# Will this change to a Trainium2 kernel pass its check?

The kernel runs 3 model parts in a row (siglip, confl, internlm) on the 8 cores of one Trainium2 chip. It is written with Tile and Bass and kept as a source tree under src/, which a build step joins into one file. The check builds it, runs it in the instruction-level simulator with the race detector on, and compares the outputs with a reference. The source before the change passes.

## The change

~~~diff
--- a/src/common/plan.py
+++ b/src/common/plan.py
@@ -14,7 +14,7 @@
 def tables():
     yield chain(0, 2176, ("ident", [128, 128], BF), ("sel", [128, 2, 32], BF), ("gsum", [128, 128], F), ("selg", [4, 128], BF), ("perm", [128, 128], BF),
                 ("fold", [128, 32], F), ("ident32", [128, 128], F))
-    yield chain(2176, 11072, ("colS", [128, 18], BF), ("colC", [128, 96], BF), ("vecS", [128, 64], F), ("vecC", [128, 96], F), ("taps", [128, 15], F),
+    yield chain(2176, 11072, ("biasA", [128, 9], BF), ("gainA", [128, 9], F), ("colC", [128, 96], BF), ("vecS", [128, 64], F), ("vecC", [128, 96], F), ("taps", [128, 15], F),
                 ("brow", [4, 8, 288], BF), ("qkvb", [128, 6], F))
     yield chain(11072, 22528, ("xown", [128, 2, 288], F), ("xn0", [128, 288], BF), ("xn1", [128, 288], BF), ("tmp0", [128, 288], F), ("tmp1", [128, 288], F),
                 ("normO", [128, 2, 256], BF), ("hsend0", [128, 288], BF), ("hsend1", [128, 288], BF), ("st", [128, 2, 6], F),
--- a/src/common/sems.py
+++ b/src/common/sems.py
@@ -3,7 +3,7 @@
 con_pool con_dve col_act fin fin1 fin2 res_in vec_in2 vec_in3 n1_dve n1_pe n1_evd n1_act qk_pe qk_dve qk_act v_pe v_act v_dve res_pe res_act
 vec_in cst_dve cst_pool vec_pe vec_dve rot_pe rot_dve rot_act tab_pe tab_dve tab_act
 glu_pe glu_act glu_dve cv_pe cv_dve cv_tr cv_act
-sent kt_pe kt_act il_pe il_dve il_act fold_dve il_fold fold_pe fold_w hand_pe y_dve""".split()
+sent kt_pe kt_act il_pe il_dve il_act fold_dve il_fold fold_pe fold_w fold_k hand_pe y_dve""".split()
 HALVES = ["own_pe", "own_dve"]
 REMOTE = ["gat0", "gat1", "sct00", "sct01", "sct10", "sct11", "conv", "yout0", "yout1", "last", "free"]
 class Sems:
--- a/src/schedule.py
+++ b/src/schedule.py
@@ -22,7 +22,6 @@
     vectors.load(nc.scalar, vs, a["rowS"], s.vec_in)
     splan.load(nc, a, stream, ins)
     consts.make(nc, a, s)
-    entry.residual_load(nc, a, s, ins, nc.scalar.partition_id())
     splan.load_rest(nc, a, stream, ins)
     pid = nc.sync.partition_id()
     cplan.load(nc, a, stream, ins, pid)
@@ -35,7 +34,9 @@
     ps, loaded = a.f32(7, vs.w), (s.vec_in, 16 * len(vs.loads))
     vectors.columns(nc, a, vs, a["rowS"], ps, loaded, s.vec_pe, slice(0, 18))
     nc.scalar.wait_ge(s.vec_pe, 1)
-    nc.scalar.copy(a["colS"][:, :], ps[:, 0:18]).then_inc(s.col_act, 1)
+    nc.scalar.copy(a["biasA"][:, :], ps[:, 0:9])
+    nc.scalar.copy(a["gainA"][:, :], ps[:, 9:18]).then_inc(s.col_act, 1)
+    entry.residual_load(nc, a, s, ins, nc.scalar.partition_id())
     nc.tensor.wait_ge(s.col_act, 1)
     vectors.columns(nc, a, vs, a["rowS"], ps, loaded, s.vec_pe, slice(18, None))
 def later_loads(nc, a, s, stream, ins):
@@ -56,6 +57,7 @@
         vectors.keep(nc, a.f32(7, vs.w), a["vecS"][:, 0 : vs.w], (s.vec_pe, 2), s.vec_dve)
         for eng in (nc.scalar, nc.vector, nc.tensor):
             eng.wait_ge(s.vec_dve, 1)
+    nc.vector.wait_ge(s.col_act, 1)
     siglip.start(nc, a, s, stream, S("b_q"), finish)
     siglip.mixes(nc, a, s, stream)
     nc.tensor.wait_ge(s.at_x, 4)
--- a/src/siglip/layer.py
+++ b/src/siglip/layer.py
@@ -5,22 +5,25 @@
 ACT = mybir.ActivationFunctionType
 def start(nc, a, s, stream, rows, finish):
     qkv.fold(nc, a, s, stream)
-    entry.residual(nc, a, s)
     for pair in range(2):
         for j in range(2):
             entry.statistics(nc, a, 2 * pair + j, stream.at(plan.X0 + 2 * pair + j))
         entry.normalize(nc, a, s, pair)
         if pair == 0:
-            qkv.scale(nc, a, s)
+            qkv.scale(nc, a, s, 0)
         for j in range(2):
             entry.turn(nc, a, s, 2 * pair + j)
             entry.keep(nc, a, s, 2 * pair + j)
         if pair == 0:
+            qkv.scale_k(nc, a, s)
             finish()
             qkv.biases(nc, a, s, rows)
+        else:
+            qkv.scale(nc, a, s, 2)
         qkv.keys(nc, a, s, pair)
     qkv.keep(nc, a, s)
     qkv.values(nc, a, s)
+    entry.residual(nc, a, s)
 def mixes(nc, a, s, stream):
     q = lambda hd, t: a["qT"][0:DH, hd, t * 128 : t * 128 + 128]
     k = lambda hd: a["kT"][0:DH, hd, :]
@@ -33,6 +36,7 @@
     exchange.credit(nc, s, s.free, *(a[n][:] for n in ("recv0", "recv1", "hall0", "hall1")))
     nc.gpsimd.wait_ge(s.free, exchange.ARRIVE)
     nc.vector.wait_ge(s.res_act, 2)
+    nc.tensor.wait_ge(s.res_act, 2)
     vectors.spread(nc, a, (4, 7), a["brow"][:, 2:4, :], a["normS"], (stream.at(plan.GM), stream.at(plan.BM)), (s.tab_pe, 0), (s.tab_act, 0))
     nc.tensor.wait_ge(s.tab_act, 2)
     nc.vector.wait_ge(s.tab_act, 2)
--- a/src/siglip/qkv.py
+++ b/src/siglip/qkv.py
@@ -5,7 +5,7 @@
 ACT = mybir.ActivationFunctionType
 BANKS = (4, 7, 5, 6)
 def fold(nc, a, s, stream):
-    t, w, ps, bias = nc.tensor, a["sw_qkv"], a.f32(4, 6), a["colS"][:, 0:9]
+    t, w, ps, bias = nc.tensor, a["sw_qkv"], a.f32(4, 6), a["biasA"]
     t.wait_ge(s.col_act, 1)
     for i in range(3):
         t.wait_ge(*stream.at(plan.WQ + i))
@@ -14,12 +14,16 @@
             for c in range(K):
                 x = t.matmul(out, w[:, i, c, hd * DH : hd * DH + DH], bias[:, c : c + 1], start=c == 0, stop=c == K - 1, skip_group_check=True)
         x.then_inc(s.fold_pe, 1)
-def scale(nc, a, s):
-    w, gain = a["sw_qkv"], a["colS"][:, 9:18]
-    nc.vector.wait_ge(s.col_act, 1)
-    for i in range(3):
-        nc.vector.wait_ge(s.fold_pe, i + 1)
-        nc.vector.tensor_tensor(w[:, i, :, :], w[:, i, :, :], gain.unsqueeze(2).broadcast_to([128, K, QKV]), ALU.mult).then_inc(s.fold_w, 1)
+def scale(nc, a, s, i):
+    w = a["sw_qkv"][:, i, :, :]
+    nc.vector.wait_ge(s.fold_pe, i + 1)
+    nc.vector.tensor_tensor(w, w, a["gainA"][:, :].unsqueeze(2).broadcast_to([128, K, QKV]), ALU.mult).then_inc(s.fold_w, 1)
+def scale_k(nc, a, s):
+    nc.scalar.wait_ge(s.fold_pe, 2)
+    for c in range(K):
+        w = a["sw_qkv"][:, 1, c, :]
+        x = nc.scalar.activation(w, w, ACT.Copy, scale=a["gainA"][:, c : c + 1])
+    x.then_inc(s.fold_k, 1)
 def biases(nc, a, s, rows):
     nc.vector.wait_ge(s.fold_pe, 3)
     nc.vector.tensor_tensor(a["qkvb"][0:DH, :], a.f32(4, 6)[0:DH, :], rows[0:DH, 0:6], ALU.add).then_inc(s.fold_dve, 1)
@@ -29,10 +33,9 @@
     t.wait_ge(s.n1_evd, 2 * h + 2)
     if not h:
         t.wait_ge(s.fold_dve, 1)
-        t.wait_ge(s.res_act, 2)
     for g in range(4):
         i, hd = g // 2, g % 2
-        t.wait_ge(s.fold_w, i + 1)
+        t.wait_ge(*((s.fold_w, 1), (s.fold_k, 1))[i])
         ps = a.f32(BANKS[g])[0:DH, h * 256 : h * 256 + 256]
         for c in range(K):
             x = t.matmul(ps, w[:, i, c, hd * DH : hd * DH + DH], h1[:, c, h * 256 : h * 256 + 256], start=c == 0, stop=c == K - 1, skip_group_check=True)
@@ -49,7 +52,7 @@
             nc.vector.tensor_scalar(a["qT"][0:DH, hd, :], ps, b, SCALE, ALU.add, ALU.mult).then_inc(s.qk_dve, 1)
 def values(nc, a, s):
     t, h1, w = nc.tensor, a["h1"], a["sw_qkv"]
-    t.wait_ge(s.fold_w, 3)
+    t.wait_ge(s.fold_w, 2)
     for u in range(4):
         ps = a.f32(u, QKV)
         for c in range(K):
~~~

## Review

The diff moves the residual, splits the gain scaling between vector and scalar engines, and replaces colS with biasA and gainA. What does siglip/layer.py order around start and mixes?

~~~text
$ cat -n src/siglip/layer.py | sed -n '1,63p'
1	from concourse import mybir
2	from src.common import attention, exchange, mlp, own, vectors
3	from src.siglip import entry, plan, qkv
4	from src.siglip.config import D, DH, EPS, FF, K, W
5	ACT = mybir.ActivationFunctionType
6	def start(nc, a, s, stream, rows, finish):
7	    qkv.fold(nc, a, s, stream)
8	    entry.residual(nc, a, s)
9	    for pair in range(2):
10	        for j in range(2):
11	            entry.statistics(nc, a, 2 * pair + j, stream.at(plan.X0 + 2 * pair + j))
12	        entry.normalize(nc, a, s, pair)
13	        if pair == 0:
14	            qkv.scale(nc, a, s)
15	        for j in range(2):
16	            entry.turn(nc, a, s, 2 * pair + j)
17	            entry.keep(nc, a, s, 2 * pair + j)
18	        if pair == 0:
19	            finish()
20	            qkv.biases(nc, a, s, rows)
21	        qkv.keys(nc, a, s, pair)
22	    qkv.keep(nc, a, s)
23	    qkv.values(nc, a, s)
24	def mixes(nc, a, s, stream):
25	    q = lambda hd, t: a["qT"][0:DH, hd, t * 128 : t * 128 + 128]
26	    k = lambda hd: a["kT"][0:DH, hd, :]
27	    v = lambda c, hd: a["V"][:, c, hd * DH : hd * DH + DH]
28	    mix = lambda hd, h: a["mixT"][0:DH, hd, h * 256 : h * 256 + 256]
29	    bias = lambda hd: a["qkvb"][0:DH, 4 + hd : 5 + hd]
30	    for sem in (s.qk_dve, s.qk_act, s.v_act, s.v_dve):
31	        nc.tensor.wait_ge(sem, 2)
32	    nc.gpsimd.wait_ge(s.v_pe, 4)
33	    exchange.credit(nc, s, s.free, *(a[n][:] for n in ("recv0", "recv1", "hall0", "hall1")))
34	    nc.gpsimd.wait_ge(s.free, exchange.ARRIVE)
35	    nc.vector.wait_ge(s.res_act, 2)
36	    vectors.spread(nc, a, (4, 7), a["brow"][:, 2:4, :], a["normS"], (stream.at(plan.GM), stream.at(plan.BM)), (s.tab_pe, 0), (s.tab_act, 0))
37	    nc.tensor.wait_ge(s.tab_act, 2)
38	    nc.vector.wait_ge(s.tab_act, 2)
39	    hooks = {5: lambda: project(nc, a, s, stream, 0, {}), 8: lambda: collect(nc, a, s, stream, 0)}
40	    attention.run(nc, a, s, 0, q, k, v, mix, bias, DH, 0, hooks)
41	    project(nc, a, s, stream, 1, {0: lambda: settle(nc, a, s, 0), "last": lambda: own.launch(nc, a, s, 0, 0, W)})
42	    collect(nc, a, s, stream, 1)
43	    settle(nc, a, s, 1)
44	    own.launch(nc, a, s, 1, 0, W)
45	def project(nc, a, s, stream, h, hooks):
46	    lhs = lambda m, u: a["mixT"][0:DH, m, h * 256 + u * 128 : h * 256 + u * 128 + 128]
47	    ready = [(s.at_x, 2 * h + 1), (s.at_x, 2 * h + 2)]
48	    mlp.down(nc, a, s, h, (6 * h, 3 * h, 3 * h), D, lhs, [DH, DH], a["sw_o"], ready, stream.at(plan.WO), True, hooks)
49	def settle(nc, a, s, h):
50	    own.average(nc, a, s, h, 0)
51	    own.normalize(nc, a, s, h, 0, W, EPS, a["normS"][:, 0, :], a["normS"][:, 1, :])
52	def up(nc, a, s, stream, h, bias, hooks):
53	    cols = a["sw_up"][:, :, 0:512].rearrange("p c (q m) -> p c m q", m=4)
54	    w = lambda c, m: cols[:, c, m, :] if m < 4 else a["sw_up"][:, c, 512:538]
55	    mlp.up(nc, a, s, h, 5 * h, K, w, FF, ACT.Gelu_apprx_tanh, lambda m: bias[0][:, m : m + 1] if m < 4 else bias[1][:, 0:1], 1, stream.at(plan.UP), hooks)
56	def down(nc, a, s, stream, h, hooks):
57	    lhs = lambda m, u: a[f"hid{h}"][0 : FF[m], m, u * 128 : u * 128 + 128]
58	    ready = [(s.up_act, 5 * h + m + 1) for m in range(5)]
59	    nc.tensor.wait_ge(*stream.at(plan.DOWN_T))
60	    mlp.down(nc, a, s, h, (12 + 6 * h, 6 + 6 * h, 6), D, lhs, FF, a["sw_down"], ready, stream.at(plan.DOWN), False, hooks)
61	def collect(nc, a, s, stream, h):
62	    own.total(nc, a, s, h, 0, W, a["brow"][:, 0, 0:W], stream.at(plan.BO))
63	    own.update(nc, a, s, h, 0, W)
~~~

The order in siglip.start is still to be set beside the code it calls. Which engine, wait and increment does each function in siglip/entry.py carry for residual, statistics, normalize, turn and keep?

~~~text
$ cat -n src/siglip/entry.py | sed -n '1,53p'
1	from concourse import bass, mybir
2	from src.common.rsqrt import rsqrt
3	from src.siglip import plan
4	from src.siglip.config import EPS, K, W
5	ALU = mybir.AluOpType
6	CUT = 5
7	def statistics(nc, a, t, loaded):
8	    v, x, st = nc.vector, a["xnat"][:, t, :], a["st1"][:, t, :, :]
9	    v.wait_ge(*loaded)
10	    for i in range(3):
11	        v.bn_stats(st[:, i, :], x[:, i * 384 : i * 384 + 384])
12	    v.drain()
13	    v.bn_aggr(a["mv1"][:, t, :], st)
14	def normalize(nc, a, s, pair):
15	    v, mv, nx = nc.vector, a["mv1"], a["nx1"][:, pair, :]
16	    v.drain()
17	    v.tensor_scalar(nx, mv[:, 2 * pair : 2 * pair + 2, 1], -1.0, -EPS, ALU.mult, ALU.add)
18	    r = rsqrt(v, nx, a["nw1"][:, pair, :, :])
19	    v.drain()
20	    for j in range(2):
21	        t = 2 * pair + j
22	        if pair:
23	            v.wait_ge(s.n1_pe, 2 * j + 2)
24	        v.tensor_scalar(a[f"xn1_{j}"][:, :], a["xnat"][:, t, :], mv[:, t, 0:1], r[:, j : j + 1], ALU.subtract, ALU.mult).then_inc(s.n1_dve, 1)
25	def turn(nc, a, s, t):
26	    p, xn = nc.tensor, a[f"xn1_{t % 2}"][:, :].rearrange("r (p c) -> r c p", c=K)
27	    p.wait_ge(s.n1_dve, t + 1)
28	    for first, last, b, sem in ((0, CUT, 0, s.n1_act), (CUT, K, 2, s.n1_evd)):
29	        if t > 1:
30	            p.wait_ge(sem, t - 1)
31	        for c in range(first, last):
32	            o = (c - first) * 128
33	            i = p.transpose(a.b16(b + t % 2)[:, o : o + 128], xn[:, c, :], a["ident"][:, :])
34	        i.then_inc(s.n1_pe, 1)
35	def keep(nc, a, s, t):
36	    out = a["h1"][:, :, t * 128 : t * 128 + 128]
37	    view = lambda b, n: a.b16(b + t % 2)[:, 0 : n * 128].rearrange("p (c t) -> p c t", c=n)
38	    nc.scalar.wait_ge(s.n1_pe, 2 * t + 1)
39	    nc.scalar.copy(out[:, 0:CUT, :], view(0, CUT)).then_inc(s.n1_act, 1)
40	    nc.vector.wait_ge(s.n1_pe, 2 * t + 2)
41	    nc.vector.tensor_copy(out[:, CUT:K, :], view(2, K - CUT)).then_inc(s.n1_evd, 1)
42	def residual_load(nc, a, s, ins, pid):
43	    for t in range(4):
44	        nc.scalar.dma_start(out=a["x64"][16 * t : 16 * t + 16, :], in_=ins["siglip_x"][bass.ds(pid * 16 + 128 * t, 16), :]).then_inc(s.res_in, 16)
45	def residual(nc, a, s):
46	    nc.tensor.wait_ge(s.res_in, 64)
47	    for h in range(2):
48	        ps, r = a.f32(5 + h, W), slice(32 * h, 32 * h + 32)
49	        for g in range(4):
50	            i = nc.tensor.matmul(ps[32 * g : 32 * g + 32, :], a["ident"][r, r], a["x64"][r, W * g : W * g + W], start=True, stop=True, skip_group_check=True)
51	        i.then_inc(s.res_pe, 1)
52	        nc.scalar.wait_ge(s.res_pe, h + 1)
53	        nc.scalar.copy(a["xown"][:, h, 0:W], ps).then_inc(s.res_act, 1)
~~~

The layer places residual last after the change. entry.py lines 45-53 show residual writing banks 5 and 6 by nc.tensor, waiting for res_in alone. Which banks, waits and readers stand in siglip/qkv.py for keys, keep and values?

~~~text
$ cat -n src/siglip/qkv.py | sed -n '1,60p'
1	from concourse import mybir
2	from src.siglip import plan
3	from src.siglip.config import DH, HEADS, K, QKV, SCALE
4	ALU = mybir.AluOpType
5	ACT = mybir.ActivationFunctionType
6	BANKS = (4, 7, 5, 6)
7	def fold(nc, a, s, stream):
8	    t, w, ps, bias = nc.tensor, a["sw_qkv"], a.f32(4, 6), a["colS"][:, 0:9]
9	    t.wait_ge(s.col_act, 1)
10	    for i in range(3):
11	        t.wait_ge(*stream.at(plan.WQ + i))
12	        for hd in range(HEADS):
13	            out = ps[0:DH, 2 * i + hd : 2 * i + hd + 1]
14	            for c in range(K):
15	                x = t.matmul(out, w[:, i, c, hd * DH : hd * DH + DH], bias[:, c : c + 1], start=c == 0, stop=c == K - 1, skip_group_check=True)
16	        x.then_inc(s.fold_pe, 1)
17	def scale(nc, a, s):
18	    w, gain = a["sw_qkv"], a["colS"][:, 9:18]
19	    nc.vector.wait_ge(s.col_act, 1)
20	    for i in range(3):
21	        nc.vector.wait_ge(s.fold_pe, i + 1)
22	        nc.vector.tensor_tensor(w[:, i, :, :], w[:, i, :, :], gain.unsqueeze(2).broadcast_to([128, K, QKV]), ALU.mult).then_inc(s.fold_w, 1)
23	def biases(nc, a, s, rows):
24	    nc.vector.wait_ge(s.fold_pe, 3)
25	    nc.vector.tensor_tensor(a["qkvb"][0:DH, :], a.f32(4, 6)[0:DH, :], rows[0:DH, 0:6], ALU.add).then_inc(s.fold_dve, 1)
26	def keys(nc, a, s, h):
27	    t, h1, w = nc.tensor, a["h1"], a["sw_qkv"]
28	    t.wait_ge(s.n1_act, 2 * h + 2)
29	    t.wait_ge(s.n1_evd, 2 * h + 2)
30	    if not h:
31	        t.wait_ge(s.fold_dve, 1)
32	        t.wait_ge(s.res_act, 2)
33	    for g in range(4):
34	        i, hd = g // 2, g % 2
35	        t.wait_ge(s.fold_w, i + 1)
36	        ps = a.f32(BANKS[g])[0:DH, h * 256 : h * 256 + 256]
37	        for c in range(K):
38	            x = t.matmul(ps, w[:, i, c, hd * DH : hd * DH + DH], h1[:, c, h * 256 : h * 256 + 256], start=c == 0, stop=c == K - 1, skip_group_check=True)
39	        x.then_inc(s.qk_pe, 1)
40	def keep(nc, a, s):
41	    for g in range(4):
42	        i, hd = g // 2, g % 2
43	        ps, b = a.f32(BANKS[g])[0:DH, :], a["qkvb"][0:DH, g : g + 1]
44	        if i:
45	            nc.scalar.wait_ge(s.qk_pe, 5 + g)
46	            nc.scalar.activation(a["kT"][0:DH, hd, :], ps, ACT.Identity, bias=b).then_inc(s.qk_act, 1)
47	        else:
48	            nc.vector.wait_ge(s.qk_pe, 5 + g)
49	            nc.vector.tensor_scalar(a["qT"][0:DH, hd, :], ps, b, SCALE, ALU.add, ALU.mult).then_inc(s.qk_dve, 1)
50	def values(nc, a, s):
51	    t, h1, w = nc.tensor, a["h1"], a["sw_qkv"]
52	    t.wait_ge(s.fold_w, 3)
53	    for u in range(4):
54	        ps = a.f32(u, QKV)
55	        for c in range(K):
56	            x = t.matmul(ps, h1[:, c, u * 128 : u * 128 + 128], w[:, 2, c, :], start=c == 0, stop=c == K - 1)
57	        x.then_inc(s.v_pe, 1)
58	        eng, sem = ((nc.scalar, s.v_act), (nc.vector, s.v_dve))[u % 2]
59	        eng.wait_ge(s.v_pe, u + 1)
60	        (eng.tensor_copy if u % 2 else eng.copy)(a["V"][:, u, 0:QKV], ps).then_inc(sem, 1)
~~~

qkv.py puts groups 2 and 3 of keys in banks 5 and 6 (line 6), read by nc.scalar in keep (lines 45-46); in values the tensor engine waits on fold_w alone. Open hazards: residual overwriting banks 5 and 6; late x64 loads; biasA and gainA placement; fold_w and fold_k counts; Copy scale in scale_k. Where does plan.py put x64, and does the 2176 to 11072 chain have room for biasA and gainA in place of colS?

~~~text
$ cat -n src/common/plan.py | sed -n '1,45p'
1	from concourse import mybir
2	BF, F = mybir.dt.bfloat16, mybir.dt.float32
3	SLAB = 208896
4	def chain(o, end, *items):
5	    out = {}
6	    for name, shape, dtype in items:
7	        n = 4 if dtype == F else 2
8	        for s in shape[1:]:
9	            n *= s
10	        out[name] = (o, shape, dtype)
11	        o += -(-n // 32) * 32
12	    assert o <= end, (items[0][0], o, end)
13	    return out
14	def tables():
15	    yield chain(0, 2176, ("ident", [128, 128], BF), ("sel", [128, 2, 32], BF), ("gsum", [128, 128], F), ("selg", [4, 128], BF), ("perm", [128, 128], BF),
16	                ("fold", [128, 32], F), ("ident32", [128, 128], F))
17	    yield chain(2176, 11072, ("colS", [128, 18], BF), ("colC", [128, 96], BF), ("vecS", [128, 64], F), ("vecC", [128, 96], F), ("taps", [128, 15], F),
18	                ("brow", [4, 8, 288], BF), ("qkvb", [128, 6], F))
19	    yield chain(11072, 22528, ("xown", [128, 2, 288], F), ("xn0", [128, 288], BF), ("xn1", [128, 288], BF), ("tmp0", [128, 288], F), ("tmp1", [128, 288], F),
20	                ("normO", [128, 2, 256], BF), ("hsend0", [128, 288], BF), ("hsend1", [128, 288], BF), ("st", [128, 2, 6], F),
21	                ("mv", [128, 2, 2], F), ("tot", [128, 2, 4], F), ("nw", [128, 2, 2, 4], F), ("y0_0", [128, 288], BF), ("y0_1", [128, 288], BF), ("y1_0", [128, 256], BF), ("y1_1", [128, 256], BF), ("y2", [128, 256], BF))
22	    yield chain(22528, 55296, ("hall0", [128, 8, 288], BF), ("hall1", [128, 8, 288], BF), ("part0", [128, 2, 1152], BF), ("part1", [128, 2, 1152], BF),
23	                ("recv0", [128, 2, 1152], BF), ("recv1", [128, 2, 1152], BF), ("hid0", [128, 5, 256], BF), ("hid1", [128, 5, 256], BF))
24	    yield chain(22528, 50176, ("h1", [128, 9, 512], BF), ("xnat", [128, 4, 1152], BF), ("xn1_0", [128, 1152], BF), ("xn1_1", [128, 1152], BF),
25	                ("st1", [128, 4, 3, 6], F), ("mv1", [128, 4, 2], F), ("nx1", [128, 2, 2], F), ("nw1", [128, 2, 2, 2], F), ("x64", [64, 1152], BF))
26	    yield chain(55296, 67776, ("qT", [128, 2, 512], BF), ("kT", [128, 2, 512], BF), ("V", [128, 4, 144], BF), ("P", [128, 3, 512], BF),
27	                ("PT", [128, 2, 512], BF), ("mixT", [128, 2, 512], BF), ("sm", [128, 4, 4], F))
28	    yield chain(67776, 86272, ("cs", [128, 2, 4, 32], BF), ("cexp", [128, 8, 128], BF), ("cosT", [128, 512], BF), ("sinT", [128, 512], BF), ("swap", [128, 128], BF),
29	                ("diag", [128, 15, 128], BF), ("uT", [128, 526], BF), ("qraw", [128, 512], BF), ("kraw", [128, 512], BF), ("vraw", [128, 2, 256], BF), ("rt", [128, 2, 256], F),
30	                ("sig", [128, 2, 256], F), ("cst", [128, 4, 6], F), ("cmv", [128, 4, 2], F), ("csq", [128, 2, 4], F), ("ctot", [128, 2, 4], F), ("cstall", [128, 8, 8], F), ("cn", [128, 4, 128], BF))
31	    yield chain(67776, 86272, ("hI", [128, 8, 128], BF), ("it1", [128, 384], F), ("it2", [128, 384], F), ("rot", [128, 384], F), ("vN", [128, 128], BF),
32	                ("snew", [128, 2], F), ("qb", [128, 256], BF), ("qI", [128, 128, 2], BF), ("sT", [128, 256], F), ("im", [128, 4], F), ("isum", [128, 8], F),
33	                ("iP", [128, 2, 128], F), ("iPb", [128, 2, 128], BF), ("idiag", [128, 2, 128], BF), ("iPT", [128, 128, 2], BF), ("mixI", [128, 256], BF))
34	    yield chain(77536, 86272, ("rowL", [4, 10, 256], BF))
35	    yield chain(94880, 128480, ("sw_qkv", [128, 3, 9, 144], BF), ("sw_o", [72, 2, 1152], BF), ("sw_up", [128, 9, 538], BF), ("sw_down", [128, 5, 1152], BF))
36	    yield chain(86272, 102656, ("vC0", [128, 64, 128], BF))
37	    yield chain(102656, 110848, ("iw_o", [128, 2, 2048], BF))
38	    yield chain(112096, 128480, ("vC1", [128, 64, 128], BF))
39	    yield chain(128480, 175584, ("cw_f1up", [128, 8, 512], BF), ("cw_f1down", [128, 4, 1024], BF), ("cw_qkv", [128, 3, 8, 128], BF), ("cw_o", [128, 1, 1024], BF),
40	                ("cw_pw1", [128, 2, 8, 128], BF), ("cw_pw2", [128, 1, 1024], BF), ("cw_f2up", [128, 8, 512], BF), ("cw_f2down", [128, 4, 1024], BF))
41	    yield chain(128480, 144864, ("iw_qkv", [128, 16, 512], BF))
42	    yield chain(175584, SLAB, ("kTc", [128, 128, 128], BF), ("ics", [128, 2, 64], BF))
43	    yield chain(55296, 67776, ("rowS", [1, 5632], BF))
44	    yield chain(191968, 208352, ("rowT", [1, 1920], BF))
45	    yield chain(86272, 94880, ("normS", [128, 2, 288], BF), ("normL", [128, 8, 256], BF))
~~~

Residual and keys share banks 5 and 6; plan.py leaves room for the new tiles, and lays x64 over the recv1 range. How is the kernel wrapped for Tile, and are its semaphore orders the sole orders?

~~~text
$ cat -n src/schedule.py | sed -n '80,159p'
80	    down1(0, {0: lambda: go(1, 1, 0), "last": lambda: out(1, 1)})
81	    up1(1, {2: lambda: got(0, 2, "b_f1down", 0.5)})
82	    down1(1, {0: lambda: go(0, 2, 1), "last": lambda: out(0, 2)})
83	    cqkv.project(nc, a, s, stream, 0, 3, (26, 6), C1, lambda: got(1, 2, "b_f1down", 0.5))
84	    go(1, 2, 1)
85	    out(1, 2)
86	    cqkv.rotate(nc, a, s, 0)
87	    warm(nc, a, 16, 4)
88	    cqkv.project(nc, a, s, stream, 1, 3, (26, 6), C1)
89	    warm(nc, a, 8, 4)
90	    cqkv.rotate(nc, a, s, 1)
91	    nc.gpsimd.wait_ge(s.gat[1], 48)
92	    for h in range(2):
93	        outputs.send(nc, s, full[0], a[f"y0_{h}"][:, :], h, s.yout0)
94	    attn.run(nc, a, s, stream, 8, 4, (32, 26, 6), lambda h: got(h, 3, "b_o", 1.0), lambda h: go(h, 3, 2), lambda h: out(h, 3))
95	    key(1)
96	    key(2)
97	    nc.tensor.wait_ge(s.dn_act, 30)
98	    nc.tensor.wait_ge(s.dn_dve, 10)
99	    for h in range(2):
100	        conv.glu(nc, a, s, stream, h, 4, C1)
101	    nc.tensor.wait_ge(s.kt_act, 6)
102	    iqkv.fold(nc, a, s, stream, C("ilm_g0"), 0)
103	    conv.taps(nc, a, s)
104	    iqkv.fold(nc, a, s, stream, C("ilm_g1"), 1)
105	    warm(nc, a, 16, 2)
106	    conv.norm(nc, a, s, C1)
107	    for j, h in enumerate((1, 0)):
108	        conv.project(nc, a, s, stream, h, (40 + 4 * j, 30 + 2 * j, 10 + 2 * j), {})
109	    nc.tensor.wait_ge(s.cv_dve, 4)
110	    for j, h in enumerate((1, 0)):
111	        key(3 + 2 * j)
112	        got(h, 4, "b_pw2", 1.0)
113	        go(h, 4, 3)
114	        out(h, 4)
115	        key(4 + 2 * j)
116	    key(7)
117	    up2 = lambda j, h, hooks: ff.up(nc, a, s, stream, h, "f2", 18 + 4 * j, 5, C("b_f2up"), cplan.F2UP, hooks)
118	    down2 = lambda j, h, hooks: ff.down(nc, a, s, stream, h, "f2", 18 + 4 * j, (48 + 4 * j, 34 + 4 * j, 14), cplan.F2DOWN, hooks)
119	    up2(0, 1, {})
120	    down2(0, 1, {})
121	    up2(1, 0, {2: lambda: got(1, 5, "b_f2down", 0.5)})
122	    def last_norm():
123	        own.average(nc, a, s, 1, 5)
124	        chain.final(nc, a, s, 1, 5)
125	        spread.run(nc, a, s, 3, 11)
126	    down2(1, 0, {0: last_norm, "last": lambda: spread.launch(nc, a, s)})
127	    nc.gpsimd.wait_ge(s.gat[1], 96)
128	def tail(nc, a, s, stream, ins, full):
129	    iplan.values(nc, a, stream, ins)
130	    got = lambda: chain.collect(nc, a, s, 0, 5, cplan.ROW["b_f2down"][1], 0.5, stream.at(cplan.B_F2))
131	    outputs.send(nc, s, full[1], a["y1_1"][:, :], 1, s.yout1)
132	    iqkv.project(nc, a, s, 6, got)
133	    own.average(nc, a, s, 0, 5)
134	    iqkv.rotate(nc, a, s, stream)
135	    chain.final(nc, a, s, 0, 5)
136	    nc.gpsimd.wait_ge(s.y_dve, 4)
137	    outputs.send(nc, s, full[1], a["y1_0"][:, :], 0, s.yout1)
138	    scores.cached(nc, a, s)
139	    scores.softmax(nc, a, s)
140	def run(tc, ins, outs):
141	    nc = tc.nc
142	    ins = {n: t[(slice(None),) * len(t.shape)] for n, t in ins.items()}
143	    a = Arena(nc, plan.SLAB)
144	    for table in plan.tables():
145	        a.place(table)
146	    s, stream = Sems(tc), Stream(tc)
147	    vs, vc, vt = vectors.Vectors(), vectors.Columns(), vectors.Vectors()
148	    full = [nc.dram_tensor(f"full{i}", list(o.shape), BF) for i, o in enumerate(outs)]
149	    with tc.tile_critical(name="blocks", done={(s.fin, 1): a.listed(None, range(8), LATER) + [full[0][:, :]]}):
150	        prologue(nc, a, s, stream, ins, vs, vc, vt)
151	        later_loads(nc, a, s, stream, ins)
152	        blocks(nc, a, s, stream, vs, vc, vt, full)
153	        for sem, n in ((s.gat[1], 96), (s.y_dve, 3), (s.yout0, 16 * 8), (s.il_dve, 1), (s.dn_act, 42), (s.dn_dve, 14), (s.up_act, 26), stream.at(iplan.ISIN)):
154	            nc.sync.wait_ge(sem, n)
155	        nc.sync.nop().then_inc(s.fin, 1)
156	    outputs.store(nc.sync, outs[0], full[0])
157	    with tc.tile_critical(name="tail", done={(s.fin1, 1): a.listed(TAIL, (0, 1, 2, 3, 4, 5)) + [full[1][:, :]]}):
158	        tail(nc, a, s, stream, ins, full)
159	        for sem, n in ((s.il_dve, 7), (s.yout1, 16 * 8), *(stream.at(iplan.VALS + c) for c in range(4))):
~~~

Lines 45-53 of entry.py carry no wait for the scalar reads of banks 5 and 6 made in qkv.keep. Which files and lines of lib/concourse hold the race detector that judges such a pair?

~~~text
$ grep -rnE 'race_detect|RaceDetect|data race|detect_race|vector_clock|happens.before' lib/concourse
(library or docs, not printed)
~~~

Schedule line 149 puts prologue, later_loads and blocks in one tile_critical region; line 157 opens another for tail. Does a tile_critical body get automatic waits between its own instructions? What do the tile page's lines on critical sections say?

~~~text
$ grep -rnE 'inside (a|the) (section|body|critical)|Critical sections|critical section|tile_critical. (body|section)' docs/trainium-docs/programming-models/02-tile.md
(library or docs, not printed)
~~~

Nothing covers the earlier scalar reads of banks 5 and 6 so far. The search pointed to 02-tile.md line 116. Does that page say who orders accesses within a section?

~~~text
$ cat -n docs/trainium-docs/programming-models/02-tile.md | sed -n '116,140p'
(library or docs, not printed)
~~~

By 02-tile.md, Tile puts no waits of its own between the instructions of a section body. Whether x64 can be overwritten through recv1 before the late residual reads it is open, since the credit stands behind v_pe at layer.py line 32. What do lines 19-44 of mlp.py (mlp.down, layer.py line 48) wait on before scattering half 1?

~~~text
$ cat -n src/common/mlp.py | sed -n '1,44p'
1	from concourse import mybir
2	from src.common import exchange, tokens
3	from src.common.exchange import ARRIVE
4	ACT = mybir.ActivationFunctionType
5	def up(nc, a, s, h, n, K, w, sizes, func, bias, arrived, loaded, hooks):
6	    t, hall, hid = nc.tensor, a[f"hall{h}"], a[f"hid{h}"]
7	    t.wait_ge(s.gat[h], ARRIVE * arrived)
8	    t.wait_ge(*loaded)
9	    for m, rows in enumerate(sizes):
10	        ps = a.f32((n + m) % 2, 256)
11	        if n + m > 1:
12	            t.wait_ge(s.up_act, n + m - 1)
13	        for c in range(K):
14	            i = t.matmul(ps[0:rows, :], w(c, m), tokens.half(hall, c), start=c == 0, stop=c == K - 1)
15	        i.then_inc(s.up_pe, 1)
16	        nc.scalar.wait_ge(s.up_pe, n + m + 1)
17	        nc.scalar.activation(hid[0:rows, m, :], ps[0:rows, :], func, bias=bias(m)[0:rows, 0:1]).then_inc(s.up_act, 1)
18	        hooks.get(m, lambda: None)()
19	def pieces(D):
20	    return [(u, lo, min(512, D - lo)) for u in range(2) for lo in range(0, D, 512)]
21	def down(nc, a, s, h, n, D, lhs, sizes, w, ready, loaded, both, hooks):
22	    t, part, count = nc.tensor, a[f"part{h}"], len(pieces(D)) // 2
23	    t.wait_ge(*loaded)
24	    t.wait_ge(s.dn_act, n[1])
25	    t.wait_ge(s.dn_dve, n[2])
26	    for q, (u, lo, cols) in enumerate(pieces(D)):
27	        ps, dve = a.f32(2 + q % 2, cols), both and q % 2
28	        if q > 1:
29	            t.wait_ge(*((s.dn_dve, n[2] + q // 2) if dve else (s.dn_act, n[1] + (q // 2 if both else q - 1))))
30	        for m, rows in enumerate(sizes):
31	            if q == 0 or (u == 1 and lo == 0):
32	                t.wait_ge(*ready[m] if q == 0 else ready[-1])
33	            i = t.matmul(ps, lhs(m, u), w[0:rows, m, lo : lo + cols], start=m == 0, stop=m == len(sizes) - 1)
34	        i.then_inc(s.dn_pe, 1)
35	        eng = nc.vector if dve else nc.scalar
36	        eng.wait_ge(s.dn_pe, n[0] + q + 1)
37	        out = part[:, u, lo : lo + cols]
38	        (eng.tensor_copy(out, ps) if dve else eng.copy(out, ps)).then_inc(s.dn_dve if dve else s.dn_act, 1)
39	        hooks.get(q, lambda: None)()
40	        if q % count == count - 1:
41	            u and hooks.get("last", lambda: None)()
42	            nc.gpsimd.wait_ge(s.dn_act, n[1] + (q // 2 if both else q) + 1)
43	            nc.gpsimd.wait_ge(s.dn_dve, n[2] + ((q + 1) // 2 if both else 0))
44	            exchange.scatter(nc, s, a[f"recv{h}"][:, u : u + 1, 0:D], part[:, u : u + 1, 0:D], s.sct[h][u])
~~~

The recv1 tile is filled by exchange.scatter at mlp.py line 44, after the credit. The order of the sender of half 1 relative to this core's late x64 read also depends on own.py. Which waits in total, average and launch tie a sender to data from every core in half 0?

~~~text
$ cat -n src/common/own.py | sed -n '1,51p'
1	from concourse import mybir
2	from src.common import exchange
3	from src.common.exchange import ARRIVE
4	from src.common.rsqrt import rsqrt
5	ALU = mybir.AluOpType
6	BANK = 5
7	def total(nc, a, s, h, k, W, bias, *loaded):
8	    t, ps, recv, sel = nc.tensor, a.f32(BANK + h, W), a[f"recv{h}"], a["sel"]
9	    t.wait_ge(s.own_dve[h], 2 * k)
10	    for load in loaded:
11	        t.wait_ge(*load)
12	    t.matmul(ps[:, :], a["selg"][:, :], bias, start=True, stop=False, skip_group_check=True)
13	    for u in range(2):
14	        t.wait_ge(s.sct[h][u], ARRIVE * (k + 1))
15	        for g in range(4):
16	            i = t.matmul(ps[32 * g : 32 * g + 32, :], sel[:, u, :], recv[:, u, g * W : g * W + W], start=False, stop=u == 1, skip_group_check=True)
17	    i.then_inc(s.own_pe[h], 1)
18	def update(nc, a, s, h, k, W, factor=1.0):
19	    v, x = nc.vector, a["xown"][:, h, 0:W]
20	    v.wait_ge(s.own_pe[h], 2 * k + 1)
21	    v.scalar_tensor_tensor(x, a.f32(BANK + h, W), factor, x, ALU.mult, ALU.add)
22	    v.drain()
23	    rows(nc, a, s, h, W)
24	def rows(nc, a, s, h, W):
25	    v, st, mv = nc.vector, a["st"][:, h, :], a["mv"][:, h, :]
26	    v.bn_stats(st, a["xown"][:, h, 0:W])
27	    v.drain()
28	    v.bn_aggr(mv, st)
29	    v.drain()
30	    v.scalar_tensor_tensor(mv[:, 1:2], mv[:, 0:1], mv[:, 0:1], mv[:, 1:2], ALU.mult, ALU.add).then_inc(s.own_dve[h], 1)
31	def average(nc, a, s, h, k):
32	    nc.tensor.wait_ge(s.own_dve[h], 2 * k + 1)
33	    nc.tensor.matmul(a.f32(BANK + h, 2), a["gsum"][:, :], a["mv"][:, h, :], start=True, stop=True).then_inc(s.own_pe[h], 1)
34	def moments(nc, a, s, h, k, eps):
35	    v, ps, tot = nc.vector, a.f32(BANK + h, 2), a["tot"][:, h, :]
36	    v.wait_ge(s.own_pe[h], 2 * k + 2)
37	    v.tensor_scalar(tot[:, 1:2], ps[:, 1:2], eps, None, ALU.add)
38	    v.drain()
39	    v.scalar_tensor_tensor(tot[:, 2:3], ps[:, 0:1], ps[:, 0:1], tot[:, 1:2], ALU.mult, ALU.subtract)
40	    return ps[:, 0:1], rsqrt(v, tot[:, 2:3], a["nw"][:, h, :, 0:1])
41	def normalize(nc, a, s, h, k, W, eps, gain, bias):
42	    v, xn, tmp, K = nc.vector, a[f"xn{h}"][:, 0:W], a[f"tmp{h}"][:, 0:W], W // 32
43	    mean, r = moments(nc, a, s, h, k, eps)
44	    v.scalar_tensor_tensor(tmp, a["xown"][:, h, 0:W], mean, gain, ALU.subtract, ALU.mult)
45	    v.drain()
46	    v.scalar_tensor_tensor(xn, tmp, r, bias, ALU.mult, ALU.add)
47	    v.drain()
48	    v.transpose(a[f"hsend{h}"][:, 0:W].rearrange("p (c t) -> p c t", c=K), xn.rearrange("p (q c) -> p c q", c=K)).then_inc(s.own_dve[h], 1)
49	def launch(nc, a, s, h, k, W):
50	    nc.gpsimd.wait_ge(s.own_dve[h], 2 * k + 2)
51	    exchange.gather(nc, s, a[f"hall{h}"][:, :, 0:W], a[f"hsend{h}"][:, 0:W], s.gat[h])
~~~

On recv1, sct of half 0 (own.py line 14) precedes the sender's half 1 in tensor order. The detector's verdict on two engines that touch one PSUM bank without a wait is still open; the search for it pointed to lib/concourse/race_detector.pyi (lines 75-241). Which lines of race_detector.pyi describe the accesses it compares and how engines' clocks meet?

~~~text
$ grep -rnE 'clock|access|PSUM|psum' lib/concourse/race_detector.pyi
(library or docs, not printed)
~~~

The search pointed to race_detector.pyi line 45, on shared PSUM banks. Do those lines make missing order or simulated overlap decisive?

~~~text
$ cat -n lib/concourse/race_detector.pyi | sed -n '26,72p'
(library or docs, not printed)
~~~

race_detector.pyi lines 45-49 make missing order decisive: two engines on one PSUM bank and quadrant with nothing ordering them conflict. Residual and the scalar kT reads meet in banks 5 and 6. Still open: ACT.Copy with a tile scale, and the number of semaphores. What does the check report for the changed kernel?

## Verdict

1. The change moves entry.residual behind qkv.values, delays the x64 loads and splits the gain scaling between vector and scalar.
2. Heaviest risk: qkv.py line 6 puts key groups 2 and 3 in banks 5 and 6; nc.scalar reads them into kT (lines 45-46). entry.py lines 48-50 write banks 5 and 6 by nc.tensor. Before, residual ran ahead of keys, and keys waited for res_act 2 (line 32).
3. Now the tensor engine goes from keys through values to residual, waiting for fold_w 2 (vector) and res_in 64 (loads issued before the kT reads). The qk_act wait, layer.py lines 30-31, comes after residual. The new res_act wait protects the banks' later users. Tile puts no waits between the instructions of a tile_critical body, and the detector judges by order, so this fires.
4. x64 (45952 to 48256) lies in recv1 (45568 to 50176), and the credit waits for v_pe 4. The sender's half 1 follows sct of half 0 (own.py line 14), which needs this core's projection after residual: closed.
5. Placement: chain rounds to 32 bytes, and colS's 64 bytes become 96, within 11072: closed. fold_w reaches 2 and fold_k 1, each from one engine; gainA is ordered by col_act and fold_pe: closed.
6. Open but light: Copy with a tile scale and the semaphore limit.

Forecast: data race.

## The check

~~~text
tile_stack_siglip_confl_internlm.py: 37 modules, 1316 lines
E   concourse.bass_interp.WorkerRaceCondition: Worker process crashed during simulation: 1 (exit code 1), 2 (exit code 1), 3 (exit code 1), 4 (exit code 1), 5 (exit code 1), 6 (exit code 1), 7 (exit code 1), 8 (exit code 1)
E   Worker 1 raised bass_rust.PsumBankConflict: PSUM bank conflict (core 0): PE WRITE(bank5) and the earlier Activation READ(bank5) both use PSUM bank 5, partitions 0-31, and nothing orders them: the earlier instruction is Activation instruction #27 and engine PE is only synchronized with Activation instructions through #26. Two engines may not access one 2048-byte PSUM bank within the same 32-partition quadrant at the same time, reads included and whether or not their bytes overlap (here partitions 0-71 on Activation and 0-31 on PE): the bank is one single-ported RAM per partition and the hardware does not arbitrate. On trn2 the NEFF runs to completion and NRT reports TRAINIUM_NC_ERROR_TYPE_PSUM_COLLISION (NRT_EXEC_COMPLETED_WITH_ERR, code 1004), a colliding read can return corrupted data and a colliding Activation or DVE write is mostly dropped; measured for every pairing of a PE write, an Activation read or write and a DVE read or write in one block, clean across quadrants and across banks. Order the two with a semaphore wait, or put them on different banks. (neuron-cc's scheduler
E   Prior Instruction I-692 : ACT Activation wait:S[qk_pe]>=7 out=[dt.bfloat16@timed_kernel/kT_144_set:[[1024, 72], [1, 512]]] in=[dt.float32@bank5_set:[[512, 72], [1, 512]], dt.float32@timed_kernel/qkvb_108_set+2:[[6, 72], [1, 1]], 1, 0] func=ActivationFunctionType.Identity  update:S[qk_act]++1 layer=timed_kernel
E   Current Instruction I-741 :  PE Matmult wait:S[res_in]>=64 out=[dt.float32@bank5_set:[[512, 32], [1, 288]]] in=[dt.bfloat16@timed_kernel/x64_142_set:[[1152, 32], [1, 288]], dt.bfloat16@timed_kernel/ident_94_set:[[128, 32], [1, 32]]] start_tensor_calc=True stop_tensor_calc=True tile_size=(32, 32) tile_position=(0, 0)  layer=timed_kernel
E   Prior READ AP: PhysicalAccessPattern(ap=[[512, 72], [1, 512]], offset=0, dtype=dt.float32, dynamic_ap_info=None, memref='bank5', memsetref='bank5_set', shape_register=None, bass_ap=None)
E   Current WRITE AP: PhysicalAccessPattern(ap=[[512, 32], [1, 288]], offset=0, dtype=dt.float32, dynamic_ap_info=None, memref='bank5', memsetref='bank5_set', shape_register=None, bass_ap=None)
E   Prior Instruction Traceback:
E     File "test_sim_stack_siglip_confl_internlm.py", line 1161, in test_tile_stack_siglip_confl_internlm
E       _rtest()
E     File "test_sim_stack_siglip_confl_internlm.py", line 867, in test_tile_stack_siglip_confl_internlm
E       _ret = tile_stack_siglip_confl_internlm_kernel(tc, ins, outs)
E     File "src/main.py:6, in tile_stack_siglip_confl_internlm_kernel
E       schedule__run(tc, ins, outs)
E     File "src/schedule.py:154, in schedule__run
E       schedule__blocks(nc, a, s, stream, vs, vc, vt, full)
E     File "src/schedule.py:61, in schedule__blocks
E       siglip_layer__start(nc, a, s, stream, S("b_q"), finish)
E     File "src/siglip/layer.py:24, in siglip_layer__start
E       siglip_qkv__keep(nc, a, s)
E     File "src/siglip/qkv.py:49, in siglip_qkv__keep
E       nc.scalar.activation(a["kT"][0:siglip_config__DH, hd, :], ps, siglip_qkv__ACT.Identity, bias=b).then_inc(s.qk_act, 1)
E   Current Instruction Traceback:
E     File "test_sim_stack_siglip_confl_internlm.py", line 1161, in test_tile_stack_siglip_confl_internlm
E       _rtest()
E     File "test_sim_stack_siglip_confl_internlm.py", line 867, in test_tile_stack_siglip_confl_internlm
E       _ret = tile_stack_siglip_confl_internlm_kernel(tc, ins, outs)
E     File "src/main.py:6, in tile_stack_siglip_confl_internlm_kernel
E       schedule__run(tc, ins, outs)
E     File "src/schedule.py:154, in schedule__run
E       schedule__blocks(nc, a, s, stream, vs, vc, vt, full)
E     File "src/schedule.py:61, in schedule__blocks
E       siglip_layer__start(nc, a, s, stream, S("b_q"), finish)
E     File "src/siglip/layer.py:26, in siglip_layer__start
E       siglip_entry__residual(nc, a, s)
E     File "src/siglip/entry.py:50, in siglip_entry__residual
E       i = nc.tensor.matmul(ps[32 * g : 32 * g + 32, :], a["ident"][r, r], a["x64"][r, siglip_config__W * g : siglip_config__W * g + siglip_config__W], start=True, stop=True, skip_group_check=True)
E   (The other workers' errors are in this exception's `raised`, and on stderr.)
1 failed
~~~

## Finding the cause

The check names bank 5, read by the scalar kT activation and written by the residual matmul with res_in as its wait. A later fault could lie in the credit, which hands recv1 over x64's bytes. What does exchange.credit do with the buffers?

~~~text
$ cat -n src/common/exchange.py | sed -n '1,8p'
1	ARRIVE = 16
2	def gather(nc, s, out, src, sem):
3	    return nc.gpsimd.remote_dma_broadcast_einops(out, src, remote_sem=sem, local_sem=s.sent, repeat="R p f -> S p R f")
4	def scatter(nc, s, out, src, sem):
5	    return nc.gpsimd.remote_dma_broadcast_einops(out, src, remote_sem=sem, local_sem=s.sent, rearrange="R (S i) u f -> S (R i) u f")
6	def credit(nc, s, sem, *bufs):
7	    i = nc.gpsimd.remote_sem_update_broadcast(sem, s.sent, release=list(bufs))
8	    assert i.ins.remote_sem_inc() == ARRIVE, i.ins.remote_sem_inc()
~~~

The credit's buffers may count as accesses to x64's bytes, and any patch on qk_act needs exact counts. Which lines of src/ now name qk_act, v_pe, res_in and res_act?

~~~text
$ grep -rnE 'qk_act|v_pe|res_in|res_act' src
src/common/sems.py:3:con_pool con_dve col_act fin fin1 fin2 res_in vec_in2 vec_in3 n1_dve n1_pe n1_evd n1_act qk_pe qk_dve qk_act v_pe v_act v_dve res_pe res_act
src/common/sems.py:5:glu_pe glu_act glu_dve cv_pe cv_dve cv_tr cv_act
src/confl/conv.py:31:        x.then_inc(s.cv_pe, 1)
src/confl/conv.py:32:        v.wait_ge(s.cv_pe, t + 1)
src/siglip/layer.py:33:    for sem in (s.qk_dve, s.qk_act, s.v_act, s.v_dve):
src/siglip/layer.py:35:    nc.gpsimd.wait_ge(s.v_pe, 4)
src/siglip/layer.py:38:    nc.vector.wait_ge(s.res_act, 2)
src/siglip/layer.py:39:    nc.tensor.wait_ge(s.res_act, 2)
src/siglip/qkv.py:49:            nc.scalar.activation(a["kT"][0:DH, hd, :], ps, ACT.Identity, bias=b).then_inc(s.qk_act, 1)
src/siglip/qkv.py:60:        x.then_inc(s.v_pe, 1)
src/siglip/qkv.py:62:        eng.wait_ge(s.v_pe, u + 1)
src/siglip/entry.py:44:        nc.scalar.dma_start(out=a["x64"][16 * t : 16 * t + 16, :], in_=ins["siglip_x"][bass.ds(pid * 16 + 128 * t, 16), :]).then_inc(s.res_in, 16)
src/siglip/entry.py:46:    nc.tensor.wait_ge(s.res_in, 64)
src/siglip/entry.py:53:        nc.scalar.copy(a["xown"][:, h, 0:W], ps).then_inc(s.res_act, 1)
~~~

credit passes the four buffers as release to remote_sem_update_broadcast, at exchange.py line 7; qk_act rises only at qkv.py line 49, twice. Does the library treat the released buffers as accesses that must be ordered at that instruction?

~~~text
$ grep -rnE 'release=|release: |`release`' lib/concourse/bass.py
(nothing)
~~~

What release does with the buffers may be answered where the function itself is declared. On which files and lines does lib/concourse define remote_sem_update_broadcast?

~~~text
$ grep -rnE remote_sem_update_broadcast lib/concourse
(library or docs, not printed)
~~~

The search of bass.py for the release argument found nothing; the next search pointed to bass_core_rust.pyi line 332 for the declaration. What does it say of the release argument?

~~~text
$ cat -n lib/concourse/bass_core_rust.pyi | sed -n '325,375p'
(library or docs, not printed)
~~~

The declaration may leave the meaning of release unexplained. Which docs lines speak of released buffers or of telling peers that a receive buffer is free?

~~~text
$ grep -rnE release= docs
(library or docs, not printed)
~~~

The printed lines do not show what release means to the detector, so the credit's effect on x64 stays open. The message shows no order from the first kT read, which raises qk_act, to the residual matmul; qkv.py line 49 raises qk_act twice, once for each of banks 5 and 6. Does one tensor wait for it ahead of the residual matmuls let the check pass?

The check names a PSUM conflict on bank 5: instruction I-692, the scalar activation of qkv.py line 49, reads keys group 2 into kT, and instruction I-741, the residual matmul of entry.py line 50, writes the same bank with res_in as its wait. The change moved entry.residual from ahead of keys to layer.py line 26, behind qkv.keep and qkv.values. In the old order keys waited for res_act 2, which kept the tensor engine out of banks 5 and 6 until the residual was copied. In the new order the banks pass the other way, from the kT reads to the residual, and the tensor engine first waits for qk_act in mixes, line 33, after residual. Bank 6 has the same gap for the second head. Two increments of qk_act mark both reads as done.

~~~diff
--- a/src/siglip/entry.py
+++ b/src/siglip/entry.py
@@ -44,6 +44,7 @@
         nc.scalar.dma_start(out=a["x64"][16 * t : 16 * t + 16, :], in_=ins["siglip_x"][bass.ds(pid * 16 + 128 * t, 16), :]).then_inc(s.res_in, 16)
 def residual(nc, a, s):
     nc.tensor.wait_ge(s.res_in, 64)
+    nc.tensor.wait_ge(s.qk_act, 2)
     for h in range(2):
         ps, r = a.f32(5 + h, W), slice(32 * h, 32 * h + 32)
         for g in range(4):
~~~

The kernel likely passes: scalar reaches both kT reads without needing the residual, so no cycle arises, and banks 5 and 6 are free before the residual writes them. The remaining risk is the credit at v_pe 4, since x64 lies in the bytes of recv1.

~~~text
tile_stack_siglip_confl_internlm.py: 37 modules, 1317 lines
Relative error of output 0 in the simulator: 3.627e-03
Relative error of output 1 in the simulator: 4.877e-03
Relative error of output 2 in the simulator: 6.304e-03
1 passed
~~~

## Why

The change moved entry.residual in src/siglip/layer.py behind qkv.keep and qkv.values. In src/siglip/qkv.py the scalar engine reads bank 5 into kT; the residual matmul in src/siglip/entry.py then writes that bank, and the tensor engine had waited for res_in but not for qk_act, whose wait came later, in mixes. The check raised PsumBankConflict on bank 5 for this pair. With one added tensor wait for qk_act 2 ahead of the residual matmuls, the kernel passed. That wait covers the kT read of bank 6 too, so the runs do not isolate that bank.

The check passed where the tensor engine waited for the earlier user's scalar reads of banks 5 and 6 (res_act 2 before the change, qk_act 2 in the patch), and failed at bank 5 without that wait.

Read before the verdict: src/siglip/layer.py:1-63, src/siglip/entry.py:1-53, src/siglip/qkv.py:1-60, src/common/plan.py:1-45, src/schedule.py:80-159, docs/trainium-docs/programming-models/02-tile.md:116-140, src/common/mlp.py:1-44, src/common/own.py:1-51, lib/concourse/race_detector.pyi:26-72.
